# Will this change to a Trainium2 kernel pass its check?

The kernel runs 3 model parts in a row (swinl, fnetl, tinyllama) on the 8 cores of one Trainium2 chip. It is written with Tile and Bass and kept as a source tree under src/, which a build step joins into one file. The check builds it, runs it in the instruction-level simulator with the race detector on, and compares the outputs with a reference. The source before the change passes.

## The change

~~~diff
--- a/src/schedule.py
+++ b/src/schedule.py
@@ -119,34 +119,34 @@
     warm(k, 6, 7, hot(k))
     done = fnetl_mlp.second_norm(k, t["y1c"][:], 1)
     rows.send(k, "y1c", t["y1g"], t["y1c"], 2, 1, done)
+    for i in range(3):
+        mlp.send(k, "d", i, k.at["y1c_1"])
     k.stream.until("w_dn3_2", k.at["y1c_1_sent"], k.at["xT1_1"], *(k.at[f"redc{i}_sent"] for i in range(3)))
     fnetl_mlp.up(k, 0, 2, (6, 7))
     for a in range(2):
         fnetl_mlp.down(k, a, 0, (6, 2)[a], (k.act, k.act))
-        fnetl_mlp.send(k, a, k.at["y1c_1"])
-    for batch, n in (("d", 3), ("e", 2)):
-        for i in range(n):
-            mlp.send(k, batch, i)
+        fnetl_mlp.send(k, a)
+    for i in range(2):
+        mlp.send(k, "e", i)
     k.stream.until("w_dn3_3", *(k.at[f"rede{i}_sent"] for i in range(2)))
 def tinyllama(k):
     inputs.gain(k)
     inputs.transposed(k)
     warm(k, 3, 6, hot(k))
     inputs.scale(k)
-    gate_up.matmuls(k, 0, {})
+    gate_up.matmuls(k, 0, {11: lambda: rest_rows(k, "d", 6, ((32, 64), (64, 80)))})
     gate_up.silu(k, 0)
     parts = lambda: fnetl_mlp.add_parts(k, (0, 1), (6, 7))
     gate_up.matmuls(k, 1, {6: lambda: gate_up.transpose(k, 0), 9: parts, 14: lambda: rest_norm(k)})
     gate_up.silu(k, 1)
-    mlp.finish(k, "d", 2, ((32, 64), (64, 80)), k.at["y0_read"])
     down.first_half(k)
-    rest_rows(k)
+    rest_rows(k, "e", 4, ((0, 32),))
     gate_up.transpose(k, 1)
     down.second_half(k)
     down.finish(k)
-def rest_rows(k):
-    mlp.finish(k, "e", 4, ((0, 32),), k.at["y0_read"])
-    mlp.send_rest(k, k.at["y0d1"], k.at["y0e1"])
+def rest_rows(k, batch, bank, ranges):
+    mlp.finish(k, batch, bank, ranges, k.at["y0_read"])
+    mlp.send_rest(k, batch)
 def rest_norm(k):
     done = fnetl_mlp.second_norm(k, k.t["y1r"][:], 7)
     rows.send_rank0(k, "y1r", k.t["y1g"], k.t["y1r"], 2, done)
--- a/src/stores.py
+++ b/src/stores.py
@@ -1,6 +1,6 @@
 ARRIVALS = {
     "xg": ("xg0", "xg1"),
-    "y0ng": ("y0ng", "y0ng_own"),
+    "y0ng": ("y0d", "y0d_own", "y0e", "y0e_own"),
     "y1g": ("y1c_0", "y1c_1", "y1r", "y1r_own"),
     **{f"y2g{n}": (f"y2_{n}",) for n in range(4)},
 }
--- a/src/swinl/mlp.py
+++ b/src/swinl/mlp.py
@@ -64,7 +64,7 @@
         k.at[f"y0{batch}{n}"] = done
         if batch == "c":
             k.exchange.send(f"xg{n}", t["xg"][:, :, c], t["y0"][80:128, c], done, repeat="R (a b) f -> S (R b) a f", sizes={"a": 3})
-def send_rest(k, *after):
-    rows = lambda r: [(k.t["y0ng"][16 * r : 16 * r + 16, g, :], k.t["y0"][16 * g : 16 * g + 16, :]) for g in range(5)]
-    to_rank0(k, "y0ng", rows, *after)
+def send_rest(k, batch):
+    rows = lambda r: [(k.t["y0ng"][16 * r : 16 * r + 16, g, :], k.t["y0"][16 * g : 16 * g + 16, :]) for g in range(*BATCHES[batch])]
+    to_rank0(k, "y0" + batch, rows, k.at[f"y0{batch}0"], k.at[f"y0{batch}1"])
 
~~~

## Review

The diff moves the sends of batch d before the stream wait and splits the y0ng exchange into a d part and an e part. Which statements does src/schedule.py hold around these places before the change, and in what order do they run?

~~~text
$ cat -n src/schedule.py | sed -n '60,139p'
60	    down.pad(k)
61	def swinl(k):
62	    nc = k.nc
63	    attention.run(k)
64	    nc.scalar.preload_act_table(ACT.Gelu_apprx_tanh)
65	    k.rank_act = nc.scalar.partition_id()
66	    k.stream.until("sin_d0", k.at["mix_got2_sent"])
67	    oproj.begin(k)
68	    mix.transpose(k, 0, 7)
69	    mix.transpose(k, 1, 4)
70	    oproj.add(k, 0)
71	    mix.transpose(k, 2, 5)
72	    oproj.add(k, 1)
73	    oproj.add(k, 2)
74	    ln_in.more_columns(k)
75	    tables.spread(k, (2, 3, 5, 6))
76	    k.pe.wait(k.at["w_up1"])
77	    warm(k, 4, 7, hot(k))
78	    ln_mid.normalize(k)
79	    ln_mid.transposed(k)
80	    ln_mid.send(k, "c")
81	    consts.pairs(k, fnetl_config.EPS)
82	    fnetl_loads.bias_row(k, k.at["x1_1"])
83	    ln_mid.send(k, "d", k.at["h2cg"])
84	    k.stream.until("sin_d1", k.at["h2cg"])
85	    tables.transpose(k)
86	    warm(k, 15, 1, hot(k))
87	    mlp.up(k, "c", (4, 5, 6))
88	    mlp.down(k, "c", (0, 2, 4), (k.dve, k.act))
89	    for i in range(3):
90	        mlp.send(k, "c", i)
91	    mlp.up(k, "d", (6, 7, 2))
92	    k.dve.wait(k.at["y0_zero"])
93	    mlp.finish(k, "c", 0, ((64, 128),))
94	    k.stream.until("w_gate0", k.at["xg1_sent"])
95	def fnetl(k):
96	    t = k.t
97	    fourier.residual(k)
98	    mlp.down(k, "d", (6, 2), (k.act, k.act))
99	    fourier.positions(k, 0, 5, k.dve)
100	    fourier.positions(k, 1, 6, k.act)
101	    ln_mid.send(k, "e", k.at["xg1"])
102	    fourier.channels(k)
103	    first_norm.run(k)
104	    warm(k, 4, 7, hot(k))
105	    mlp.up(k, "e", (6, 7, 0))
106	    first_norm.send(k, 2, 1)
107	    k.stream.until("w_gate2", k.at["x1g2_1_sent"])
108	    warm(k, 6, 7, hot(k))
109	    rows.transpose(k, 2, "x1g2", (2, 3))
110	    first_norm.send(k, 0, 2, k.at["x1g2_1"])
111	    warm(k, 3, 7, hot(k))
112	    fnetl_mlp.up(k, 2, 3, (0, 1, 6, 5))
113	    fnetl_mlp.down(k, 2, 2, 4, (k.dve, k.act))
114	    k.stream.until("w_up33", k.at["red2_2_sent"])
115	    mlp.down(k, "e", (6, 2), (k.act, k.act))
116	    for a in range(2):
117	        rows.transpose(k, a, "x1g0", (2, 3))
118	    fnetl_mlp.add_parts(k, (2,), (0, 1))
119	    warm(k, 6, 7, hot(k))
120	    done = fnetl_mlp.second_norm(k, t["y1c"][:], 1)
121	    rows.send(k, "y1c", t["y1g"], t["y1c"], 2, 1, done)
122	    k.stream.until("w_dn3_2", k.at["y1c_1_sent"], k.at["xT1_1"], *(k.at[f"redc{i}_sent"] for i in range(3)))
123	    fnetl_mlp.up(k, 0, 2, (6, 7))
124	    for a in range(2):
125	        fnetl_mlp.down(k, a, 0, (6, 2)[a], (k.act, k.act))
126	        fnetl_mlp.send(k, a, k.at["y1c_1"])
127	    for batch, n in (("d", 3), ("e", 2)):
128	        for i in range(n):
129	            mlp.send(k, batch, i)
130	    k.stream.until("w_dn3_3", *(k.at[f"rede{i}_sent"] for i in range(2)))
131	def tinyllama(k):
132	    inputs.gain(k)
133	    inputs.transposed(k)
134	    warm(k, 3, 6, hot(k))
135	    inputs.scale(k)
136	    gate_up.matmuls(k, 0, {})
137	    gate_up.silu(k, 0)
138	    parts = lambda: fnetl_mlp.add_parts(k, (0, 1), (6, 7))
139	    gate_up.matmuls(k, 1, {6: lambda: gate_up.transpose(k, 0), 9: parts, 14: lambda: rest_norm(k)})
~~~

The printed lines showed the order around the change; the changed call mlp.send(k, "d", i, k.at["y1c_1"]) passes a further argument. What are the signatures of send, finish and send_rest in src/swinl/mlp.py, which semaphores do they take, and which memory do they read and write?

~~~text
$ cat -n src/swinl/mlp.py | sed -n '1,75p'
1	from src.common.gather import to_rank0
2	from src.common.lanes import copy
3	from src.common.types import ACT, OP
4	from src.swinl.config import BATCHES, HIDDEN_TILES
5	from src.swinl.ln_in import col
6	def up(k, batch, banks):
7	    nc, t = k.nc, k.t
8	    lo, hi = BATCHES[batch]
9	    blocks, arrivals = hi - lo, k.at[f"h2{batch}g"]
10	    w = t["w_up1"][:].rearrange("p k (c m) -> p k m c", m=HIDDEN_TILES)
11	    k.pe.wait(k.at["w_up1"])
12	    step = 6 // len(arrivals)
13	    outs, last = [], {}
14	    for i, arrived in enumerate(arrivals):
15	        for m in range(HIDDEN_TILES):
16	            if i == 0:
17	                k.take(banks[m])
18	                outs.append(k.arena.bank(banks[m])[:, : 128 * blocks])
19	            k.pe.wait(arrived)
20	            for kt in range(step * i, step * i + step):
21	                last[m] = nc.tensor.matmul(outs[m], lhsT=w[:, kt, m, :], rhs=t[f"h2{batch}g"][:, :, kt, :], start=kt == 0, stop=kt == 5)
22	            if i == len(arrivals) - 1:
23	                gelu(k, batch, m, outs[m], k.pe.mark(last[m]), banks[m])
24	def gelu(k, batch, m, out, ready, bank):
25	    blocks = BATCHES[batch][1] - BATCHES[batch][0]
26	    k.act.wait(ready)
27	    dst = k.t["hid" + batch][:, m].rearrange("p a (r b) -> p r a b", b=16)
28	    src = out.rearrange("p (r a b) -> p r a b", a=blocks, b=16)
29	    k.at[f"hid{batch}{m}"] = k.act.mark(k.nc.scalar.activation(dst, src, ACT.Gelu_apprx_tanh, bias=col(k, "b_up", m)))
30	    k.give([k.at[f"hid{batch}{m}"]], bank)
31	def down(k, batch, banks, lanes):
32	    nc, t = k.nc, k.t
33	    k.pe.wait(k.at["w_dn1"], *(k.at[f"hid{batch}{m}"] for m in range(HIDDEN_TILES)))
34	    lo, hi = BATCHES[batch]
35	    for i in range(hi - lo):
36	        done, b0 = [], banks[i % len(banks)]
37	        k.take(b0, b0 + 1)
38	        for n, lane in enumerate(lanes):
39	            out = k.arena.bank(b0 + n)[:, :384]
40	            for m in range(HIDDEN_TILES):
41	                inst = nc.tensor.matmul(out, lhsT=t["hid" + batch][:, m, i, :], rhs=t["w_dn1"][:, m, 384 * n : 384 * n + 384], start=m == 0, stop=m == 2)
42	            lane.wait(k.pe.mark(inst))
43	            done.append(copy(k, lane, t["part" + batch][:, i, 384 * n : 384 * n + 384], out))
44	            k.give([done[n]], b0 + n)
45	        k.at[f"part{batch}{i}"] = done
46	def send(k, batch, i, *after):
47	    dst, src = (k.t[name + batch][:, i, :] for name in ("red", "part"))
48	    k.exchange.send(f"red{batch}{i}", dst, src, k.at[f"part{batch}{i}"], *after, rearrange="R (S b) f -> S (R b) f")
49	def finish(k, batch, b0, rows, *after):
50	    nc, t = k.nc, k.t
51	    lo, hi = BATCHES[batch]
52	    k.take(b0, b0 + 1)
53	    for n in range(2):
54	        c, out = slice(384 * n, 384 * n + 384), k.arena.bank(b0 + n)[:, :384]
55	        nc.tensor.matmul(out, lhsT=t["ones"][:], rhs=t["b_dn1"][:, c], start=True, stop=False)
56	        for g in range(lo, hi):
57	            k.pe.wait(k.at[f"red{batch}{g - lo}"])
58	            at = 128 - 16 * g
59	            inst = nc.tensor.matmul(out, lhsT=t["wsel"][:, at : at + 128], rhs=t["red" + batch][:, g - lo, c], start=False, stop=g == hi - 1)
60	        k.dve.wait(k.pe.mark(inst), k.at["x1s1"], *after)
61	        for r0, r1 in rows:
62	            done = k.dve.mark(nc.vector.tensor_tensor(out=t["y0"][r0:r1, c], in0=out[r0:r1, :], in1=t["x1"][r0:r1, c], op=OP.add))
63	        k.give([done], b0 + n)
64	        k.at[f"y0{batch}{n}"] = done
65	        if batch == "c":
66	            k.exchange.send(f"xg{n}", t["xg"][:, :, c], t["y0"][80:128, c], done, repeat="R (a b) f -> S (R b) a f", sizes={"a": 3})
67	def send_rest(k, *after):
68	    rows = lambda r: [(k.t["y0ng"][16 * r : 16 * r + 16, g, :], k.t["y0"][16 * g : 16 * g + 16, :]) for g in range(5)]
69	    to_rank0(k, "y0ng", rows, *after)
~~~

mlp.send takes a semaphore as after and the new argument fits; finish reads redd and writes y0; send_rest uses to_rank0 under a name. The next question is who defines to_rank0, where ARRIVALS is used, and which places name y0ng, y0d or y0e across the source.

~~~text
$ grep -rnE 'y0ng|y0d|y0e|ARRIVALS|to_rank0|arrivals\(|stores\b' src
src/swinl/mlp.py:1:from src.common.gather import to_rank0
src/swinl/mlp.py:68:    rows = lambda r: [(k.t["y0ng"][16 * r : 16 * r + 16, g, :], k.t["y0"][16 * g : 16 * g + 16, :]) for g in range(5)]
src/swinl/mlp.py:69:    to_rank0(k, "y0ng", rows, *after)
src/swinl/plan.py:53:    ("y0ng", "out", 0, [128, 5, 768], BF16),
src/schedule.py:1:from src import stores
src/schedule.py:29:        k.close(done, stores.arrivals(k))
src/schedule.py:30:    stores.run(k, outs)
src/schedule.py:149:    mlp.send_rest(k, k.at["y0d1"], k.at["y0e1"])
src/common/gather.py:7:def to_rank0(k, name, pieces, *after):
src/fnetl/rows.py:1:from src.common.gather import to_rank0
src/fnetl/rows.py:17:    to_rank0(k, name, pieces, *after)
src/stores.py:1:ARRIVALS = {
src/stores.py:3:    "y0ng": ("y0ng", "y0ng_own"),
src/stores.py:7:def arrivals(k):
src/stores.py:8:    return {name: [k.at[m] for m in marks] for name, marks in ARRIVALS.items()}
src/stores.py:14:        (y0[:640, :].rearrange("(g p) c -> p g c", p=128), t["y0ng"][:]),
~~~

The mlp code leaves to_rank0 to src/common/gather.py, named by its import. Which semaphores, queues and names does to_rank0 set there for a transfer to rank 0?

~~~text
$ cat -n src/common/gather.py | sed -n '1,70p'
1	from concourse.libnrt import ArmIdentity
2	from concourse.replica_groups import CoreAddress, get_dma_mask_from_physical, logical_to_physical_core_id
3	def route(arm):
4	    phys = logical_to_physical_core_id(arm.logical - arm.logical % 8, arm.node_id_4)
5	    to = CoreAddress.from_physical(phys)
6	    return to.pnc, to.rid, get_dma_mask_from_physical(arm.pa.phys, phys)
7	def to_rank0(k, name, pieces, *after):
8	    got, sent = k.tc.alloc_semaphore(f"{name}_got", fresh=True), k.tc.alloc_semaphore(f"{name}_sent")
9	    n, g = len(pieces(0)), k.nc.gpsimd
10	    chip = [ArmIdentity(i, n=512) for i in range(8)]
11	    total = n * sum(route(arm)[2].bit_count() for arm in chip if arm.logical % 8)
12	    k.pool.wait(*after)
13	    for arm in g.switch_core_id():
14	        rank = arm.logical % 8
15	        engines = 0
16	        if rank:
17	            pid, rid, mask = route(arm)
18	            engines = mask.bit_count()
19	            for dst, src in pieces(rank):
20	                g.remote_dma(dst, src, remote_sem=got, local_sem=sent, pid=pid, routing_id=rid, dma_engine_mask=mask)
21	            g.sem_inc(got, total)
22	        if engines < 16:
23	            g.sem_inc(sent, n * (16 - engines))
24	    k.at[name] = got, total
25	    k.sent.append((sent, 16 * n))
26	    k.at[name + "_own"] = k.pool_side.load(pieces(0))
~~~

The grep listed y0ng in plan, mlp and stores, and to_rank0 takes two semaphores per name, one of them fresh, waits on pool and appends to k.sent. Which other tiles lie at the y0ng output in src/swinl/plan.py, and where are y0, redd and partd placed?

~~~text
$ cat -n src/swinl/plan.py | sed -n '1,70p'
1	from src.common.types import BF16, F32
2	PLAN = [
3	    ("w_q", "w_in", 0, [128, 6, 384], BF16),
4	    ("w_k", "w_in", 4608, [128, 6, 384], BF16),
5	    ("w_v", "w_in", 9216, [128, 6, 384], BF16),
6	    ("vtab", "w_in", 13824, [128, 3, 480], BF16),
7	    ("w_o", "w_o", 0, [128, 6, 768], BF16),
8	    ("w_up1", "w_mlp1", 0, [128, 6, 384], BF16),
9	    ("w_dn1", "w_mlp1", 4608, [128, 3, 768], BF16),
10	    ("colb", "const", 1152, [128, 48], BF16),
11	    ("rows", "const", 1248, [6, 128], BF16),
12	    ("cols", "const", 1504, [128, 60], F32),
13	    ("b_o", "const", 1760, [1, 768], BF16),
14	    ("b_dn1", "const", 3296, [1, 768], BF16),
15	    ("st1", "const", 4832, [128, 2, 12], F32),
16	    ("mv1", "const", 4928, [128, 2, 4], F32),
17	    ("mx", "const", 4960, [128, 6, 4], F32),
18	    ("rs", "const", 5056, [128, 3, 8], F32),
19	    ("st2", "const", 5152, [128, 12], F32),
20	    ("mv2", "const", 5216, [128, 4], F32),
21	    ("xw", "w_in", 16704, [128, 2, 768], BF16),
22	    ("p", "w_in", 19776, [128, 2, 4, 256], BF16),
23	    ("xn", "w_l3", 0, [128, 2, 768], BF16),
24	    ("hT", "w_l3", 3072, [128, 6, 256], BF16),
25	    ("qT", "w_l3", 6144, [128, 3, 256], BF16),
26	    ("kT", "w_l3", 7680, [128, 3, 256], BF16),
27	    ("v", "w_l3", 9216, [128, 2, 12, 33], BF16),
28	    ("pT", "w_l3", 10816, [128, 2, 8, 128], BF16),
29	    ("mix", "w_l3", 14912, [128, 3, 2, 128], BF16),
30	    ("mix_got", "w_l3", 17984, [128, 3, 2, 128], BF16),
31	    ("mixT", "w_l3", 19520, [128, 2, 3, 4, 32], BF16),
32	    ("x_got", "w_l3", 21056, [128, 2, 768], BF16),
33	    ("b_v", "w_l3", 24128, [1, 384], BF16),
34	    ("x1", "x2", 0, [128, 768], F32),
35	    ("xn2", "x2", 3072, [128, 768], BF16),
36	    ("y0", "x2", 4608, [128, 768], BF16),
37	    ("h2c", "x2", 6144, [128, 6, 48], BF16),
38	    ("h2d", "x2", 6720, [128, 6, 48], BF16),
39	    ("h2e", "x2", 7296, [128, 6, 32], BF16),
40	    ("h2cg", "w_l3", 45056, [128, 8, 6, 48], BF16),
41	    ("hidc", "w_l3", 49664, [128, 3, 3, 128], BF16),
42	    ("partc", "w_l3", 51968, [128, 3, 768], BF16),
43	    ("redc", "w_l3", 56576, [128, 3, 768], BF16),
44	    ("h2eg", "w_l3", 61184, [128, 8, 6, 32], BF16),
45	    ("hide", "w_l3", 64256, [128, 3, 2, 128], BF16),
46	    ("parte", "w_l3", 65792, [128, 2, 768], BF16),
47	    ("h2dg", "w_in", 0, [128, 8, 6, 48], BF16),
48	    ("hidd", "w_in", 4608, [128, 3, 3, 128], BF16),
49	    ("partd", "w_in", 6912, [128, 3, 768], BF16),
50	    ("redd", "w_in", 11520, [128, 3, 768], BF16),
51	    ("rede", "w_in", 16128, [128, 2, 768], BF16),
52	    ("xg", "x2", 7680, [128, 3, 768], BF16),
53	    ("y0ng", "out", 0, [128, 5, 768], BF16),
54	]
~~~

The plan puts redd at 11520 to 16128 and rede from 16128 in w_in. The finish of batch d waits on y0_read. Where in src are y0_read and the handling of k.sent, k.at and the exchange defined?

~~~text
$ grep -rnE 'y0_read|_read"|k\.sent|self\.sent|class |def (close|take|give|put|until|send|load|wait|mark|then)\b' src
src/swinl/ln_mid.py:42:def send(k, batch, *after):
src/swinl/mlp.py:46:def send(k, batch, i, *after):
src/schedule.py:141:    mlp.finish(k, "d", 2, ((32, 64), (64, 80)), k.at["y0_read"])
src/schedule.py:148:    mlp.finish(k, "e", 4, ((0, 32),), k.at["y0_read"])
src/common/arena.py:13:class Arena:
src/common/arena.py:24:    def put(self, name, zone, offset, shape, dtype):
src/common/stream.py:4:class Stream:
src/common/stream.py:18:    def until(self, last, *after):
src/common/stream.py:33:class Side:
src/common/stream.py:36:    def load(self, parts, *after):
src/common/lanes.py:1:class Lane:
src/common/lanes.py:4:    def mark(self, inst):
src/common/lanes.py:8:    def wait(self, *marks):
src/common/lanes.py:17:    def then(self, inst):
src/common/exchange.py:1:class Exchange:
src/common/exchange.py:4:    def send(self, name, dst, src, *after, **form):
src/common/exchange.py:12:        k.sent.append(k.at[name + "_sent"])
src/common/gather.py:25:    k.sent.append((sent, 16 * n))
src/common/kernel.py:5:class Kernel:
src/common/kernel.py:12:        self.t, self.at, self.sent = {}, {}, []
src/common/kernel.py:16:    def put(self, plan):
src/common/kernel.py:19:    def take(self, *banks):
src/common/kernel.py:22:    def give(self, marks, *banks):
src/common/kernel.py:25:    def close(self, done, early):
src/common/kernel.py:26:        for sem, n in self.sent:
src/build.py:43:class Module:
src/build.py:112:            self.edit(n.lineno, line.index(n.name.encode(), line.index(b"class " if isinstance(n, ast.ClassDef) else b"def ", n.col_offset) + 4), n.name, self.prefix + n.name)
src/build.py:158:def load(name):
src/fnetl/mlp.py:38:def send(k, a, *after):
src/fnetl/rows.py:4:def send(k, name, dst, src, a, blocks, *after):
src/fnetl/first_norm.py:13:def send(k, a, blocks, *after):
src/fnetl/fourier.py:23:    k.at["y0_read"] = k.pe.mark(inst)
~~~

y0_read is set at src/fnetl/fourier.py line 23. The mlp.send of batch d gains a wait and fnetl_mlp.send loses one. On which engine does src/common/exchange.py wait and issue, and which receive and send counts does it set?

~~~text
$ cat -n src/common/exchange.py | sed -n '1,40p'
1	class Exchange:
2	    def __init__(self, k):
3	        self.k, self.n = k, 0
4	    def send(self, name, dst, src, *after, **form):
5	        k, tc = self.k, self.k.tc
6	        got, sent = tc.alloc_semaphore(f"got_{self.n}", fresh=True), tc.alloc_semaphore(f"sent_{self.n}")
7	        self.n += 1
8	        k.pool.wait(*after)
9	        i = k.nc.gpsimd.remote_dma_broadcast_einops(dst, src, remote_sem=got, local_sem=sent, **form)
10	        k.at[name] = got, i.ins.remote_sem_inc()
11	        k.at[name + "_sent"] = sent, k.nc.gpsimd.remote_dma_broadcast_local_sem_inc
12	        k.sent.append(k.at[name + "_sent"])
~~~

The new rest_rows runs as a hook at 11 of the first gate_up.matmuls with banks 6 and 7. Which banks and engines does src/tinyllama/gate_up.py use there, and when is a hook called?

~~~text
$ cat -n src/tinyllama/gate_up.py | sed -n '1,70p'
1	from src.common.types import ACT, BF16, OP
2	from src.tinyllama.config import CHUNKS
3	from src.tinyllama.inputs import ORDER
4	BANKS = ((0, 1), (4, 5))
5	def matmuls(k, c, between):
6	    nc, t = k.nc, k.t
7	    lo, hi = CHUNKS[c]
8	    k.take(*BANKS[c])
9	    for i, kt in enumerate(ORDER):
10	        k.pe.wait(k.at[f"hT3_{kt}"], k.at[f"w_gate{kt // 4}"], k.at[f"w_up3{kt // 4}"])
11	        for b, w in zip(BANKS[c], ("w_gate", "w_up3")):
12	            inst = nc.tensor.matmul(k.arena.bank(b)[:, : hi - lo], lhsT=t["hT3"][:, kt, :], rhs=t[w][:, kt, lo:hi], start=i == 0, stop=i == 15)
13	        if i in between:
14	            between[i]()
15	    k.at[f"gu{c}"] = k.pe.mark(inst)
16	def silu(k, c):
17	    nc, t = k.nc, k.t
18	    lo, hi = CHUNKS[c]
19	    g, u = (k.arena.bank(b)[:, : hi - lo] for b in BANKS[c])
20	    th, gated = t["th"][:, lo:hi], t["gated"][:, lo:hi]
21	    k.act.wait(k.at[f"gu{c}"], k.at["rms"])
22	    k.dve.wait(k.act.mark(nc.scalar.activation(th, g, ACT.Tanh, scale=t["ms"][:, 3:4])))
23	    k.dve.then(nc.vector.scalar_tensor_tensor(out=gated, in0=th, scalar=1.0, in1=g, op0=OP.add, op1=OP.mult))
24	    k.at[f"hid3_{c}"] = k.dve.mark(nc.vector.scalar_tensor_tensor(out=t["hid3"][:, lo:hi], in0=u, scalar=t["ms"][:, 4:5], in1=gated, op0=OP.mult, op1=OP.mult))
25	    k.give([k.at[f"hid3_{c}"]], *BANKS[c])
26	def transpose(k, c):
27	    nc, t = k.nc, k.t
28	    lo, hi = CHUNKS[c]
29	    b = 2 + c
30	    k.take(b)
31	    k.pe.wait(k.at[f"hid3_{c}"])
32	    pt = k.arena.bank(b, dtype=BF16)[:, :384].rearrange("p (k c) -> p k c", c=128)
33	    for j in range(3):
34	        at = lo + 128 * j
35	        w = min(128, hi - at)
36	        inst = nc.tensor.transpose(pt[:w, j, :], t["hid3"][:, at : at + w], t["ident"][:])
37	    k.act.wait(k.pe.mark(inst))
38	    if c == 0:
39	        done = k.act.mark(nc.scalar.copy(t["hidT3"][:, :3, :], pt))
40	    else:
41	        nc.scalar.copy(t["hidT3"][:, 3:5, :], pt[:, :2, :])
42	        done = k.act.mark(nc.scalar.copy(t["hidT3"][:64, 5, :], pt[:64, 2, :]))
43	    k.at[f"hidT3_{c}"] = done
44	    k.give([done], b)
~~~

The sends of blocks 0 and 1 of the fnetl branch lose their y1c_1 argument at line 126 of the schedule. What do send, up, down and add_parts of src/fnetl/mlp.py wait for, and which banks and tiles do they touch?

~~~text
$ cat -n src/fnetl/mlp.py | sed -n '1,75p'
1	from src.common.lanes import copy
2	from src.common.types import ACT, OP
3	from src.fnetl import norm
4	from src.fnetl.config import HIDDEN_TILES
5	def up(k, lo, hi, banks):
6	    nc, t = k.nc, k.t
7	    w_up = t["w_up2"][:].rearrange("p k (c m) -> p k m c", m=4)
8	    k.pe.wait(k.at["w_up2_0"], k.at["w_up2_1"], *(k.at[f"xT{a}_{h}"] for a in range(lo, hi) for h in range(2)))
9	    for m in range(HIDDEN_TILES):
10	        b = banks[m % len(banks)]
11	        k.take(b)
12	        out = k.arena.bank(b)[:, : 128 * (hi - lo)]
13	        for kt in range(8):
14	            inst = nc.tensor.matmul(out, lhsT=w_up[:, kt, m, :], rhs=t["xT"][:, kt, lo:hi, :].rearrange("p a r -> p (a r)"), start=kt == 0, stop=kt == 7)
15	        k.act.wait(k.pe.mark(inst), k.at["tT"])
16	        dst = t["hid2"][:, m, lo:hi, :].rearrange("p a r -> p (a r)")
17	        k.at[f"hid2_{lo}_{m}"] = k.act.mark(nc.scalar.activation(dst, out, ACT.Gelu_apprx_tanh, bias=t["b_up2"][:, m : m + 1]))
18	        k.give([k.at[f"hid2_{lo}_{m}"]], b)
19	def down(k, a, lo, b0, lanes):
20	    nc, t = k.nc, k.t
21	    k.take(b0, b0 + 1)
22	    k.pe.wait(k.at["w_dn2"])
23	    last = []
24	    for m in range(HIDDEN_TILES):
25	        k.pe.wait(k.at[f"hid2_{lo}_{m}"])
26	        for n in range(2):
27	            inst = nc.tensor.matmul(k.arena.bank(b0 + n), lhsT=t["hid2"][:, m, a, :], rhs=t["w_dn2"][:, m, 512 * n : 512 * n + 512], start=m == 0, stop=m == 3)
28	            if m == 3:
29	                last.append(k.pe.mark(inst))
30	    done = []
31	    for n, lane in enumerate(lanes):
32	        lane.wait(last[n])
33	        done.append(copy(k, lane, t["part2"][:, a, 512 * n : 512 * n + 512], k.arena.bank(b0 + n)))
34	        k.give([done[n]], b0 + n)
35	    k.at[f"part2_{a}"] = done
36	    if a == 2:
37	        send(k, a)
38	def send(k, a, *after):
39	    t = k.t
40	    k.exchange.send(f"red2_{a}", t["red2"][:, a, :], t["part2"][:, a, :], k.at[f"part2_{a}"], *after, rearrange="R (S b) f -> S (R b) f")
41	def add_parts(k, blocks, banks):
42	    nc, t = k.nc, k.t
43	    b, b_stats = banks
44	    k.take(b)
45	    v = k.arena.bank(b)
46	    k.pe.wait(k.at["b_dn2"])
47	    for h in range(2):
48	        nc.tensor.matmul(v[64 * h : 64 * h + 64, :], lhsT=t["ones"][:, :64], rhs=t["b_dn2"][:, 512 * h : 512 * h + 512], start=True, stop=False, skip_group_check=True)
49	    for a in blocks:
50	        k.pe.wait(k.at[f"red2_{a}"])
51	        for h in range(2):
52	            at = 128 - 16 * a
53	            inst = nc.tensor.matmul(v[64 * h : 64 * h + 64, :], lhsT=t["wsel"][:, at : at + 64], rhs=t["red2"][:, a, 512 * h : 512 * h + 512], start=False, stop=a == blocks[-1], skip_group_check=True)
54	    k.dve.wait(k.pe.mark(inst), k.at["x1f"])
55	    m = k.dve.then(nc.vector.tensor_tensor(out=t["t1"][:], in0=v, in1=t["x1f"][:], op=OP.add))
56	    k.give([m], b)
57	    norm.half_stats(k, t["t1"][:], b_stats, m)
58	def second_norm(k, out, bank):
59	    return norm.apply(k, out, k.t["t1"][:], "g_b0", "b_b0", norm.join(k, bank))
~~~

Finish d takes banks 6 and 7, then add_parts takes 6 with stats on 7. Each exchange waits on pool only. Hazards: bytes of redd or y0ng shared, y1c_1 moved, bank 6 or 7, a semaphore limit, a pool or PE block. Which tiles does every plan place in w_in, x2 and out?

~~~text
$ grep -rnE '"(w_in|x2|out)", [0-9]+|"(w_in|x2|out)":' src
src/swinl/plan.py:3:    ("w_q", "w_in", 0, [128, 6, 384], BF16),
src/swinl/plan.py:4:    ("w_k", "w_in", 4608, [128, 6, 384], BF16),
src/swinl/plan.py:5:    ("w_v", "w_in", 9216, [128, 6, 384], BF16),
src/swinl/plan.py:6:    ("vtab", "w_in", 13824, [128, 3, 480], BF16),
src/swinl/plan.py:21:    ("xw", "w_in", 16704, [128, 2, 768], BF16),
src/swinl/plan.py:22:    ("p", "w_in", 19776, [128, 2, 4, 256], BF16),
src/swinl/plan.py:34:    ("x1", "x2", 0, [128, 768], F32),
src/swinl/plan.py:35:    ("xn2", "x2", 3072, [128, 768], BF16),
src/swinl/plan.py:36:    ("y0", "x2", 4608, [128, 768], BF16),
src/swinl/plan.py:37:    ("h2c", "x2", 6144, [128, 6, 48], BF16),
src/swinl/plan.py:38:    ("h2d", "x2", 6720, [128, 6, 48], BF16),
src/swinl/plan.py:39:    ("h2e", "x2", 7296, [128, 6, 32], BF16),
src/swinl/plan.py:47:    ("h2dg", "w_in", 0, [128, 8, 6, 48], BF16),
src/swinl/plan.py:48:    ("hidd", "w_in", 4608, [128, 3, 3, 128], BF16),
src/swinl/plan.py:49:    ("partd", "w_in", 6912, [128, 3, 768], BF16),
src/swinl/plan.py:50:    ("redd", "w_in", 11520, [128, 3, 768], BF16),
src/swinl/plan.py:51:    ("rede", "w_in", 16128, [128, 2, 768], BF16),
src/swinl/plan.py:52:    ("xg", "x2", 7680, [128, 3, 768], BF16),
src/swinl/plan.py:53:    ("y0ng", "out", 0, [128, 5, 768], BF16),
src/common/arena.py:4:    "w_in": 24576,
src/common/arena.py:10:    "out": 25600,
src/common/arena.py:11:    "x2": 17760,
src/common/consts.py:13:    ("diff", "w_in", 23872, [128, 128], F32),
src/tinyllama/plan.py:15:    ("red3", "w_in", 0, [96, 2048], BF16),
src/tinyllama/plan.py:16:    ("y2", "w_in", 21248, [128, 512], BF16),
src/tinyllama/plan.py:18:    *((f"y2g{n}", "out", 19968 + 1024 * n, [128, 512], BF16) for n in range(4)),
src/fnetl/plan.py:9:    ("g_a0", "x2", 12288, [128, 512], BF16),
src/fnetl/plan.py:10:    ("b_a0", "x2", 13312, [128, 512], BF16),
src/fnetl/plan.py:11:    ("g_b0", "x2", 14336, [128, 512], BF16),
src/fnetl/plan.py:12:    ("b_b0", "x2", 15360, [128, 512], BF16),
src/fnetl/plan.py:13:    ("y1r", "x2", 16384, [128, 512], BF16),
src/fnetl/plan.py:24:    ("t1", "w_in", 19200, [128, 512], F32),
src/fnetl/plan.py:29:    ("red2", "out", 7680, [128, 3, 1024], BF16),
src/fnetl/plan.py:30:    ("y1g", "out", 13824, [128, 3, 1024], BF16),
~~~

The list shows y0ng at 0 to 7680 of out next to red2, y1g and y2g, and redd below t1 at 19200 of w_in with only early tiles over it. The mark y0_read guards the later write to y0 rows 32 to 80. What does src/fnetl/fourier.py read from y0 and xg before it sets that mark at line 23, and on which engines?

~~~text
$ cat -n src/fnetl/fourier.py | sed -n '1,60p'
1	from src.common.lanes import copy
2	def positions(k, n, bank, lane):
3	    nc, t = k.nc, k.t
4	    k.take(bank)
5	    k.pe.wait(k.at[f"xg{n}"], k.at["tT"])
6	    out = k.arena.bank(bank)[:, :384].rearrange("p (m c) -> p m c", c=128)
7	    for m in range(3):
8	        f = 3 * n + m
9	        for a in range(3):
10	            inst = nc.tensor.matmul(out[:, m, :], lhsT=t["xg"][:, a, 128 * f : 128 * f + 128], rhs=t["tT"][:, a].rearrange("p j c -> p (j c)"), start=a == 0, stop=a == 2)
11	    lane.wait(k.pe.mark(inst))
12	    k.at[f"pq{n}"] = copy(k, lane, t["pq"][:, 3 * n : 3 * n + 3].rearrange("p m j c -> p m (j c)"), out)
13	    k.give([k.at[f"pq{n}"]], bank)
14	def residual(k):
15	    nc, t = k.nc, k.t
16	    k.take(4)
17	    k.pe.wait(k.at["y0c1"])
18	    y = k.arena.bank(4)
19	    own, y0 = t["ident"][:, 80:128], t["y0"]
20	    nc.tensor.matmul(y[0:48, :], lhsT=own, rhs=y0[:, 0:512], start=True, stop=False, skip_group_check=True)
21	    nc.tensor.matmul(y[64:112, 0:256], lhsT=own, rhs=y0[:, 512:768], start=True, stop=False, skip_group_check=True)
22	    inst = nc.tensor.matmul(y[64:112, 256:512], lhsT=own, rhs=y0[:, 0:256], start=False, stop=False, skip_group_check=True)
23	    k.at["y0_read"] = k.pe.mark(inst)
24	def channels(k):
25	    nc, t = k.nc, k.t
26	    y = k.arena.bank(4)
27	    for j, name in enumerate(("cos_d", "sin_d")):
28	        for kt in range(8):
29	            k.pe.wait(k.at[f"{name}{kt // 4}"], k.at[f"pq{kt % 6 // 3}"])
30	            for h in range(2):
31	                inst = nc.tensor.matmul(
32	                    y[64 * h : 64 * h + 64, :],
33	                    lhsT=t["pq"][:, kt % 6, j, :],
34	                    rhs=t[name][:, kt, 512 * h : 512 * h + 512],
35	                    start=False,
36	                    stop=j == 1 and kt == 7,
37	                    skip_group_check=True,
38	                )
39	    k.at["fourier"] = k.pe.mark(inst)
~~~

The split adds one more to_rank0, with two semaphores, one of them fresh, and a pool_side semaphore. Which values has BATCHES, and does any further line name the zone out or reuse tiles there?

~~~text
$ grep -rnE 'BATCHES =|"out"|HIDDEN_TILES =|alloc_semaphore|"x2"|CHUNKS =|side\.load' src
src/swinl/config.py:3:HIDDEN_TILES = 3
src/swinl/config.py:4:BATCHES = {"c": (5, 8), "d": (2, 5), "e": (0, 2)}
src/swinl/plan.py:34:    ("x1", "x2", 0, [128, 768], F32),
src/swinl/plan.py:35:    ("xn2", "x2", 3072, [128, 768], BF16),
src/swinl/plan.py:36:    ("y0", "x2", 4608, [128, 768], BF16),
src/swinl/plan.py:37:    ("h2c", "x2", 6144, [128, 6, 48], BF16),
src/swinl/plan.py:38:    ("h2d", "x2", 6720, [128, 6, 48], BF16),
src/swinl/plan.py:39:    ("h2e", "x2", 7296, [128, 6, 32], BF16),
src/swinl/plan.py:52:    ("xg", "x2", 7680, [128, 3, 768], BF16),
src/swinl/plan.py:53:    ("y0ng", "out", 0, [128, 5, 768], BF16),
src/swinl/loads.py:19:    k.at["colb_in"] = k.act_side.load([cols["g_a"], cols["b_a"]] + rows)
src/swinl/loads.py:22:    k.at["vtab"] = k.act_side.load([(t["vtab"][32 * i : 32 * i + 32, :, :], table(i)) for i in range(4)])
src/swinl/loads.py:27:    k.at["colb"] = k.sp_side.load(k.late_cols + flat)
src/common/arena.py:10:    "out": 25600,
src/common/arena.py:11:    "x2": 17760,
src/common/stream.py:7:        self.ring = [k.tc.alloc_semaphore(f"load_{i}") for i in range(RING + HEAD)]
src/common/stream.py:37:        sem = self.k.tc.alloc_semaphore(f"{self.name}_{self.n}")
src/common/lanes.py:3:        self.e, self.sem, self.n, self.seen = engine, tc.alloc_semaphore(f"{name}_lane"), 0, {}
src/common/exchange.py:6:        got, sent = tc.alloc_semaphore(f"got_{self.n}", fresh=True), tc.alloc_semaphore(f"sent_{self.n}")
src/common/gather.py:8:    got, sent = k.tc.alloc_semaphore(f"{name}_got", fresh=True), k.tc.alloc_semaphore(f"{name}_sent")
src/common/gather.py:26:    k.at[name + "_own"] = k.pool_side.load(pieces(0))
src/tinyllama/config.py:2:CHUNKS = ((0, 384), (384, 704))
src/tinyllama/plan.py:18:    *((f"y2g{n}", "out", 19968 + 1024 * n, [128, 512], BF16) for n in range(4)),
src/tinyllama/loads.py:16:    k.at["g_colb"] = k.sp_side.load([(k.t["g_colb"][:].rearrange("p (h k) -> p h k", h=2), src)])
src/fnetl/config.py:3:HIDDEN_TILES = 4
src/fnetl/plan.py:9:    ("g_a0", "x2", 12288, [128, 512], BF16),
src/fnetl/plan.py:10:    ("b_a0", "x2", 13312, [128, 512], BF16),
src/fnetl/plan.py:11:    ("g_b0", "x2", 14336, [128, 512], BF16),
src/fnetl/plan.py:12:    ("b_b0", "x2", 15360, [128, 512], BF16),
src/fnetl/plan.py:13:    ("y1r", "x2", 16384, [128, 512], BF16),
src/fnetl/plan.py:29:    ("red2", "out", 7680, [128, 3, 1024], BF16),
src/fnetl/plan.py:30:    ("y1g", "out", 13824, [128, 3, 1024], BF16),
src/fnetl/loads.py:19:    k.at["t_rows"] = k.pool_side.load(parts)
src/fnetl/loads.py:23:    k.at["rows2"] = k.sp_side.load(parts)
src/fnetl/loads.py:25:    k.at["b_dn2"] = k.sp_side.load([(k.t["b_dn2"][:], k.ins["fnetl_b_m0down"][:].unsqueeze(0))], *after)
~~~

BATCHES gives d blocks 2 to 5 and e blocks 0 to 2, matching rows 32 to 80 and 0 to 32, and the zone out holds four groups of tiles without overlap. The split keeps the five pieces, three for d and two for e. The open point is the semaphore budget. Does the changed kernel pass the check?

## Verdict

1. The change sends redd before the two red2 sends, finishes batch d inside gate_up.matmuls 0 on banks 6 and 7, and splits y0ng into y0d and y0e.
2. Wait on y1c_1: exchange.py line 8 waits on pool. The first d send still waits before red2 and rede follow.
3. Bytes: redd (11520 to 16128 of w_in) has over it w_v and vtab, tiles of the attention stage, which likely ended before y1c_1; t1 starts at 19200. y0ng ends at 7680 of out, where red2 starts, so an earlier write on rank 0 meets no other tile.
4. y0: d writes rows 32 to 80 and e rows 0 to 32, so the d transfer reads no row that e writes. The DVE waits for y0_read, set in fourier.residual.
5. Banks: finish takes 6 and 7 after fnetl_mlp.down gave them; add_parts takes 6 and passes 7 to half_stats. Chunk 0 holds 0 and 1.
6. Blocking: PE waits for redd, whose sends stand earlier on pool and need partd and y1c_1. No later instruction is needed.
7. Counts: gather.py scales total by the pieces, and each name has its own semaphores. stores lists all four marks.
8. Open: the semaphore limit; three more semaphores and unchanged pieces likely fit. The greatest risk, the early y0ng write, comes out safe.

Forecast: passes.

## The check

~~~text
tile_stack_swinl_fnetl_tinyllama.py: 39 modules, 1388 lines
Relative error of output 0 in the simulator: 4.185e-03
Relative error of output 1 in the simulator: 5.133e-03
Relative error of output 2 in the simulator: 6.572e-03
1 passed
~~~

## What the pass rests on

The changed kernel passed, as forecast, so the semaphore limit left open was not exceeded. The safety of the split rests most on the pool wait for y0d0, y0d1, y0e0 and y0e1 that send_rest passes to to_rank0. Does the race detector report the read of y0 once that wait is gone?

In src/swinl/mlp.py send_rest passes the two DVE marks of its batch to to_rank0, whose pool wait stands ahead of the remote transfers and of the own load. These marks put the DVE writes of y0 rows 32 to 80 for d, and 0 to 32 for e, before the DMA reads of the same rows. Without them pool likely issues the d transfer right after the earlier sends, while PE still waits for redd, and nothing orders the DVE writes with the DMA reads.

~~~diff
--- a/src/swinl/mlp.py
+++ b/src/swinl/mlp.py
@@ -66,5 +66,5 @@
             k.exchange.send(f"xg{n}", t["xg"][:, :, c], t["y0"][80:128, c], done, repeat="R (a b) f -> S (R b) a f", sizes={"a": 3})
 def send_rest(k, batch):
     rows = lambda r: [(k.t["y0ng"][16 * r : 16 * r + 16, g, :], k.t["y0"][16 * g : 16 * g + 16, :]) for g in range(*BATCHES[batch])]
-    to_rank0(k, "y0" + batch, rows, k.at[f"y0{batch}0"], k.at[f"y0{batch}1"])
+    to_rank0(k, "y0" + batch, rows)
 
~~~

The detector should report a data race: a RaceCondition between the DVE tensor_tensor of mlp.finish that writes y0 and a DMA that reads y0 for the transfer to rank 0 or the own load.

~~~text
tile_stack_swinl_fnetl_tinyllama.py: 39 modules, 1388 lines
E   concourse.bass_interp.WorkerRaceCondition: Worker process crashed during simulation: 3 (exit code 1), 4 (exit code 1), 6 (exit code 1), 7 (exit code 1), 8 (exit code 1)
E   Worker 3 raised bass_rust.RaceCondition: Single-core race (core 2)
E   WRITE(timed_kernel/y0_139) without proper synchronization with prior op READ(timed_kernel/y0_139) that updates y0d_sent to 16, but this WRITE only waited on y0d_sent >= 0. The prior op reads the source of core 2's remote-DMA group 27: 0 of 1 directions arrived. The prior op is SDMA packets on hostgen queue block 1 (after this core's REBASE #1) engines 0,1,2,3,4,5,6,7,8,9,10,11,12,13,14,15 (#27 on engine 0).
E   Prior Instruction I-1788 :  PL RemoteDMAHostgenTriggerAnt out=[dt.bfloat16@timed_kernel/y0ng_156_set+124416:[[3840, 16], [1, 768]]] in=[dt.bfloat16@timed_kernel/y0_139_set+24576:[[768, 16], [1, 768]]] local_sem_update=SyncUpdate(sync_type='semaphore', id=179, ant_name='y0d_sent', update_mode='sem-add-imm', update_value=16, update_reg=None) dma_engine_masks=[65535] alu_ops=[0] n_srcs=[1] n_dsts=[1] dst_core_ids=[4] dst_routing_ids=[0] dst_write_sems=[178] dst_write_sem_names=['y0d_got'] src_core_ids=[256] src_read_sems=[256] src_read_sem_names=['']  layer=timed_kernel
E   Current Instruction I-1746 : DVE TensorTensor wait:S[pe_lane]>=104 out=[dt.bfloat16@timed_kernel/y0_139_set+24576:[[768, 32], [1, 384]]] in=[dt.float32@arena_psum_set+134144:[[4096, 32], [1, 384]], dt.float32@timed_kernel/x1_137_set+24576:[[768, 32], [1, 384]]] op=AluOpType.add  update:S[dve_lane]++1 layer=timed_kernel
E   Prior READ AP: PhysicalAccessPattern(ap=[[768, 16], [1, 768]], offset=24576, dtype=dt.bfloat16, dynamic_ap_info=None, memref='timed_kernel/y0_139', memsetref='timed_kernel/y0_139_set', shape_register=None, bass_ap=None)
E   Current WRITE AP: PhysicalAccessPattern(ap=[[768, 32], [1, 384]], offset=24576, dtype=dt.bfloat16, dynamic_ap_info=None, memref='timed_kernel/y0_139', memsetref='timed_kernel/y0_139_set', shape_register=None, bass_ap=None)
E   Shadow view of prior READ:1381
E   Shadow view of current WRITE:1440
E   Prior Instruction Traceback:
E     File "test_sim_stack_swinl_fnetl_tinyllama.py", line 1161, in test_tile_stack_swinl_fnetl_tinyllama
E       _rtest()
E     File "test_sim_stack_swinl_fnetl_tinyllama.py", line 867, in test_tile_stack_swinl_fnetl_tinyllama
E       _ret = tile_stack_swinl_fnetl_tinyllama_kernel(tc, ins, outs)
E     File "src/main.py:6, in tile_stack_swinl_fnetl_tinyllama_kernel
E       schedule__run(tc, ins, outs)
E     File "src/schedule.py:28, in schedule__run
E       schedule__tinyllama(k)
E     File "src/schedule.py:137, in schedule__tinyllama
E       tinyllama_gate_up__matmuls(k, 0, {11: lambda: schedule__rest_rows(k, "d", 6, ((32, 64), (64, 80)))})
E     File "src/tinyllama/gate_up.py:14, in tinyllama_gate_up__matmuls
E       between[i]()
E     File "src/schedule.py:137, in <lambda>
E       tinyllama_gate_up__matmuls(k, 0, {11: lambda: schedule__rest_rows(k, "d", 6, ((32, 64), (64, 80)))})
E     File "src/schedule.py:149, in schedule__rest_rows
E       swinl_mlp__send_rest(k, batch)
E     File "src/swinl/mlp.py:69, in swinl_mlp__send_rest
E       common_gather__to_rank0(k, "y0" + batch, rows)
E     File "src/common/gather.py:20, in common_gather__to_rank0
E       g.remote_dma(dst, src, remote_sem=got, local_sem=sent, pid=pid, routing_id=rid, dma_engine_mask=mask)
E   Current Instruction Traceback:
E     File "test_sim_stack_swinl_fnetl_tinyllama.py", line 1161, in test_tile_stack_swinl_fnetl_tinyllama
E       _rtest()
E     File "test_sim_stack_swinl_fnetl_tinyllama.py", line 867, in test_tile_stack_swinl_fnetl_tinyllama
E       _ret = tile_stack_swinl_fnetl_tinyllama_kernel(tc, ins, outs)
E     File "src/main.py:6, in tile_stack_swinl_fnetl_tinyllama_kernel
E       schedule__run(tc, ins, outs)
E     File "src/schedule.py:28, in schedule__run
E       schedule__tinyllama(k)
E     File "src/schedule.py:137, in schedule__tinyllama
...
E     File "src/swinl/mlp.py:62, in swinl_mlp__finish
E       done = k.dve.mark(nc.vector.tensor_tensor(out=t["y0"][r0:r1, c], in0=out[r0:r1, :], in1=t["x1"][r0:r1, c], op=common_types__OP.add))
E   caused by RuntimeError: in instruction I-1746: OpDebugInfo(OpDebugInfoData { op_name: None, tensorizer_id: None, filename: Some("tile_stack_swinl_fnetl_tinyllama.py"), lineno: Some(943), bass_funcname: Some("swinl_mlp__finish"), kernel_name: Some("test_tile_stack_swinl_fnetl_tinyllama:timed_kernel"), 
E   (The other workers' errors are in this exception's `raised`, and on stderr.)
1 failed
~~~

## Why

In src/swinl/mlp.py, send_rest now handles one batch at a time and passes that batch's two DVE marks, y0d0 and y0d1 for d, to to_rank0. In src/common/gather.py, the pool waits for them before issuing the transfers that read y0. With these waits the check passed. Without them for both batches, worker 3 raised RaceCondition: on core 2 the tensor_tensor of finish wrote y0 rows that a y0d transfer read, without proper synchronization between the two. The runs do not isolate the e marks, the earlier redd sends, banks 6 and 7 or the split arrivals in src/stores.py.

In these runs, the transfers of y0 rows to rank 0 held where the pool first waited for the last DVE marks of those rows, and the y0d transfer raced once the marks were dropped.

Read before the verdict: src/schedule.py:60-139, src/swinl/mlp.py:1-75, src/common/gather.py:1-70, src/swinl/plan.py:1-70, src/common/exchange.py:1-40, src/tinyllama/gate_up.py:1-70, src/fnetl/mlp.py:1-75, src/fnetl/fourier.py:1-60.
